# Will this change to a Trainium2 kernel pass its check?

The kernel runs 3 model parts in a row (fnetl, yuan, dsdec) on the 8 cores of one Trainium2 chip. It is written with Tile and Bass and kept as a source tree under src/, which a build step joins into one file. The check builds it, runs it in the instruction-level simulator with the race detector on, and compares the outputs with a reference. The source before the change passes.

## The change

~~~diff
--- a/src/common/constants.py
+++ b/src/common/constants.py
@@ -1,19 +1,19 @@
 import numpy as np
 from concourse import mybir
+from src.common.layout import vector
 from src.common.stream import Load
 COPY = mybir.ActivationFunctionType.Copy
 IDENT, TURN_Y, TURN_D, CAUSAL, BLOCKS = 0, 128, 256, 384, 512
 MASKED = -float(2**100)
 VECTORS = {}
 _COLUMNS = (
-    ("fnetl_g_a0", 8), ("fnetl_b_a0", 8), ("fnetl_b_m0up", 4), ("fnetl_b_m0down", 8), ("fnetl_g_b0", 8), ("fnetl_b_b0", 8),
-    ("yuan_g_a", 16), ("yuan_g_m", 16), ("dsdec_g_a", 16), ("dsdec_g_c", 4), ("dsdec_g_m", 16), ("dsdec_cos", 1), ("dsdec_sin", 1),
+    ("fnetl_g_a0", 8, 8), ("fnetl_b_a0", 8, 8), ("fnetl_b_m0up", 4, 4), ("fnetl_b_m0down", 8, 8), ("fnetl_g_b0", 8, 8), ("fnetl_b_b0", 8, 8),
+    ("yuan_g_a", 16, 8), ("yuan_g_m", 16, 8), ("dsdec_g_a", 16, 8), ("dsdec_g_m", 16, 8),
 )
 _at = 0
-for _name, _blocks in _COLUMNS:
-    VECTORS[_name] = (_at, _blocks)
+for _name, _blocks, _span in _COLUMNS:
+    VECTORS[_name] = (_at, _blocks, _span)
     _at += _blocks
-ROWS = _at
 def tables():
     t = np.zeros((128, 640), np.float32)
     t[:, :128] = np.eye(128)
@@ -26,22 +26,15 @@
         t[32 * b : 32 * b + 32, BLOCKS + b] = 1.0
     return t
 def vec(kit, name, first=0, count=None):
-    at, blocks = VECTORS[name]
-    return kit.arena["VEC"][:, at + first : at + first + (blocks if count is None else count)]
+    at, blocks, _ = VECTORS[name]
+    return kit.arena["VECB"][:, at + first : at + first + (blocks if count is None else count)]
+def vector_loads(kit, layer):
+    return [vector(kit, name, at, span) for name, (at, _, span) in VECTORS.items() if name.startswith(layer)]
 def start_tables(kit, engine):
-    a, ins, rows = kit.arena, kit.ins, kit.arena["VECR"]
+    a = kit.arena
     table = kit.nc.inline_tensor(tables(), name="tables")
     kit.stream.start(Load("IDF", a["IDF"], a["IDF"][:], table[:, 0:128]))
-    loads = [Load("TABF", a["TABF"], a["TABF"][:], table[:, 128:640])]
-    for name, (at, blocks) in VECTORS.items():
-        src = ins[name]
-        if name in ("dsdec_cos", "dsdec_sin"):
-            src = src[:, :].unsqueeze(1).to_broadcast([1, 4, 32])
-            dst = rows[at : at + 1, :].rearrange("a (r w) -> a r w", r=4)
-        else:
-            src, dst = src[:].rearrange("(r w) -> r w", w=128), rows[at : at + blocks, :]
-        loads.append(Load(name, rows, dst, src))
-    kit.stream.aside(engine, loads)
+    kit.stream.aside(engine, [Load("TABF", a["TABF"], a["TABF"][:], table[:, 128:640])])
 def cast_tables(kit):
     nc, dve, a, hold = kit.nc, kit.dve, kit.arena, kit.stream.hold
     hold(nc.vector, "IDF")
@@ -49,12 +42,7 @@
     nc.vector.memset(a["ONES_B"][:], 1.0)
     nc.vector.memset(a["EPS"][:], 1e-6)
     return identity
-def turn_vectors(kit, bank):
-    nc, pe, dve, a = kit.nc, kit.pe, kit.dve, kit.arena
-    kit.stream.hold(nc.vector, "TABF")
-    nc.vector.tensor_copy(a["CB"][:, 128:640], a["TABF"][:])
-    kit.stream.hold(nc.tensor, "TABF")
-    turned = a.bank(bank, ROWS, dtype=mybir.dt.bfloat16)
-    pe.hold(nc.vector, pe.tick(nc.tensor.transpose(turned, a["VECR"][:ROWS, :], a["CB"][:ROWS, :ROWS])))
-    return dve.tick(nc.vector.tensor_copy(a["VEC"][:, :ROWS], turned))
+def cast_rest(kit):
+    kit.stream.hold(kit.nc.vector, "TABF")
+    kit.dve.tick(kit.nc.vector.tensor_copy(kit.arena["CB"][:, 128:640], kit.arena["TABF"][:]))
 
--- /dev/null
+++ b/src/common/layout.py
@@ -0,0 +1,16 @@
+from src.common.stream import Load
+def cols(block, span=8, size=1024):
+    first = size * (block // span)
+    return slice(first + block % span, first + size, span)
+def load(kit, place, name, pieces=1, *, span=8, key=None):
+    a, src, out = kit.arena[place], kit.ins[name], []
+    for first in range(0, src.shape[0], 128 * span):
+        whole = src[first : first + 128 * span, :].rearrange("(p k) f -> p k f", k=span)
+        at, step = first // 128, span // pieces
+        out += [Load(key or place, a, a[:, at + i : at + i + step, :], whole[:, i : i + step, :]) for i in range(0, span, step)]
+    return out
+def vector(kit, name, at, span=8):
+    src, vecb = kit.ins[name], kit.arena["VECB"]
+    blocks = src.shape[0] // 128
+    return Load(name, vecb, vecb[:, at : at + blocks].rearrange("p (h k) -> p h k", k=span), src[:].rearrange("(h p k) -> p h k", p=128, k=span))
+
--- a/src/common/plan.py
+++ b/src/common/plan.py
@@ -14,7 +14,8 @@
     "CB": ("K", 0, (128, 640), bf),
     "ONES_B": ("K", 1280, (128, 128), bf),
     "IDF": ("K", 1536, (128, 128), f32),
-    "VEC": ("K", 2048, (128, 114), f32),
+    "VECB": ("K", 2048, (128, 108), bf),
+    "TURN3": ("K", 2272, (128, 2), bf),
     "EPS": ("K", 2528, (128, 1), f32),
     "COS2": ("K", 2560, (128, 320), bf),
     "SIN2": ("K", 3200, (128, 320), bf),
@@ -29,7 +30,6 @@
     "PT": ("C", 4160, (128, 8, 2, 80), bf),
     "XO": ("C", 6720, (128, 1024), bf),
     "TABF": ("C", 8768, (128, 512), f32),
-    "VECR": ("C", 11328, (128, 128), bf),
     "CSN": ("C", 11584, (128, 2, 3, 128), bf),
     "Y0R": ("C", 13120, (128, 1024), bf),
     "WU1": ("D", 0, (128, 8, 512), bf),
@@ -46,8 +46,7 @@
     "X1B1": ("E", 27520, (128, 4, 80), bf),
     "X1R": ("E", 28160, (128, 8, 80), f32),
     "H1": ("E", 30720, (128, 4, 640), bf),
-    "FOLD": ("H", 0, (128, 4, 256), f32),
-    "BAB": ("E", 21760, (128, 8), bf),
+    "FOLD": ("H", 0, (128, 4, 256), bf),
     "Y0T": ("E", 35840, (128, 8, 80), bf),
     "WG": ("A", 0, (128, 16, 688), bf),
     "WU": ("A", 22016, (128, 16, 688), bf),
--- a/src/dsdec/loads.py
+++ b/src/dsdec/loads.py
@@ -1,6 +1,6 @@
+from src.common import constants, layout
 from src.common.stream import Load
-from src.dsdec.config import HID, KC, KD, MINE, TILES
-from src.yuan.loads import halves
+from src.dsdec.config import HID, KC, MINE, TILES
 def cache(kit):
     a, ins, out = kit.arena, kit.ins, []
     for b in range(MINE):
@@ -8,12 +8,22 @@
         out += [Load("LAT", a["LAT"], a["LAT"][:, b, t : t + 4], whole[:, t : t + 4]) for t in (0, 4)]
     rot = ins["dsdec_rot_past"][:, :, :].rearrange("b (p t) c -> p b t c", t=TILES)
     return out + [Load("ROT", a["ROT"], a["ROT"][:], rot)]
+def angles(kit):
+    t, out = kit.arena["TURN3"], []
+    for c, name in enumerate(("dsdec_cos", "dsdec_sin")):
+        out += [Load("TURN3", t, t[32 * h : 32 * h + 32, c : c + 1], kit.ins[name][:, :].rearrange("o e -> e o")) for h in range(2)]
+    return out
+def latent(kit, place, name):
+    return Load(place, kit.arena[place], kit.arena[place][:], kit.ins[name][:, :, :].rearrange("(p k) h e -> p k (h e)", k=KC))
 def plan(kit):
-    a, ins, out = kit.arena, kit.ins, cache(kit)
-    for place, name in (("WUK", "dsdec_w_uk"), ("WUV", "dsdec_w_uv")):
-        out.append(Load(place, a[place], a[place][:], ins[name][:, :, :].rearrange("(k p) h e -> p k (h e)", k=KC)))
-    out += halves(kit, "WQ3", "dsdec_w_q", KD) + halves(kit, "WKV", "dsdec_w_kv", KD, 1) + halves(kit, "WO3", "dsdec_w_o", 2)
-    out += halves(kit, "WG3", "dsdec_w_gate", KD, 4) + halves(kit, "WU3", "dsdec_w_up", KD, 4)
+    a, ins, out = kit.arena, kit.ins, constants.vector_loads(kit, "dsdec") + angles(kit) + cache(kit)
+    out += [latent(kit, "WUK", "dsdec_w_uk"), latent(kit, "WUV", "dsdec_w_uv")]
+    out += layout.load(kit, "WQ3", "dsdec_w_q") + layout.load(kit, "WKV", "dsdec_w_kv")
+    src = ins["dsdec_w_o"]
+    out += [Load("WO3", a["WO3"], a["WO3"][:, h, :], src[128 * h : 128 * h + 128, :]) for h in range(2)]
+    gate, up = layout.load(kit, "WG3", "dsdec_w_gate", 2), layout.load(kit, "WU3", "dsdec_w_up", 2)
+    for pair in zip(gate, up):
+        out += pair
     wd, src = a["WD3"], ins["dsdec_w_down"]
     out += [Load("WD3", wd, wd[:, k, :], src[128 * k : 128 * k + 128, :]) for k in range(5)]
     return out + [Load("WD3", wd, wd[: HID - 640, 5, :], src[640:HID, :])]
--- a/src/dsdec/new_token.py
+++ b/src/dsdec/new_token.py
@@ -1,4 +1,5 @@
 from concourse import mybir
+from src.common.layout import cols
 from src.dsdec.config import DOWN, KC, LATENT, MINE
 ACTF, ALU, BF = mybir.ActivationFunctionType, mybir.AluOpType, mybir.dt.bfloat16
 def run(kit, rows_bank, turned_bank, key_bank):
@@ -18,7 +19,7 @@
     dve.hold(nc.tensor, dve.tick(nc.vector.scalar_tensor_tensor(lat, rows[:, :LATENT], rate, a["GCR"][:, :], ALU.mult, ALU.mult)))
     turned = a.bank(turned_bank, 4 * KC, dtype=BF)
     for k in range(KC):
-        nc.tensor.transpose(turned[:, 4 * k : 4 * k + 3], a["LNB"][:MINE, 128 * k : 128 * k + 128], ident[:MINE, :MINE])
+        nc.tensor.transpose(turned[:, 4 * k : 4 * k + 3], a["LNB"][:MINE, cols(k, KC, LATENT)], ident[:MINE, :MINE])
     key = a.bank(key_bank, MINE, rows=64)
     ins = nc.tensor.matmul(key, a["M3S"][:DOWN, :], a["GQ"][:DOWN, 7, 30:33], start=True, stop=True)
     pe.hold(nc.vector, pe.tick(ins))
--- a/src/dsdec/stage_attend.py
+++ b/src/dsdec/stage_attend.py
@@ -1,5 +1,6 @@
 from concourse import mybir
 from src.common.constants import BLOCKS
+from src.common.layout import cols
 from src.dsdec import new_token
 from src.dsdec.config import KC, MINE, SCALE, TILES
 ACTF, ALU, AX, BF = mybir.ActivationFunctionType, mybir.AluOpType, mybir.AxisListType, mybir.dt.bfloat16
@@ -95,7 +96,7 @@
         act.hold(nc.tensor, mixed)
         turned = a.bank(7, KC * ROWS, dtype=BF)
         for k in range(KC):
-            ins = nc.tensor.transpose(turned[:, ROWS * k : ROWS * k + ROWS], a["CTX"][:ROWS, 128 * k : 128 * k + 128], a["CB"][:ROWS, :ROWS])
+            ins = nc.tensor.transpose(turned[:, ROWS * k : ROWS * k + ROWS], a["CTX"][:ROWS, cols(k, KC, 128 * KC)], a["CB"][:ROWS, :ROWS])
         pe.hold(nc.vector, pe.tick(ins))
         out = a["CS"][:].rearrange("p s (k h) -> p s k h", h=2)
         src = turned.rearrange("p (k r) -> p k r", r=32)[:, :, 0:16].rearrange("p k (s h) -> p s k h", h=2)
--- a/src/dsdec/stage_cache.py
+++ b/src/dsdec/stage_cache.py
@@ -1,5 +1,6 @@
 from concourse import mybir
-from src.common.constants import IDENT, TURN_D, vec
+from src.common.constants import IDENT, TURN_D
+from src.common.layout import cols
 from src.dsdec.config import KC, TILES
 ALU, BF = mybir.AluOpType, mybir.dt.bfloat16
 def turn_tiles(kit, banks, jobs):
@@ -22,21 +23,21 @@
     with kit.section("dsdec_prepare") as s:
         nc.vector.memset(a["QP"][:], 0.0)
         nc.vector.memset(a["QS"][:], 0.0)
-        turn = nc.vector.tensor_scalar_mul(a["M3"][:64, 64:128], a["CB"][:64, TURN_D : TURN_D + 64], vec(kit, "dsdec_sin")[:64])
+        turn = nc.vector.tensor_scalar_mul(a["M3"][:64, 64:128], a["CB"][:64, TURN_D : TURN_D + 64], a["TURN3"][:64, 1:2])
         dve.tick(turn)
         dve.chain()
-        m3, cos = a["M3"][:64, 0:64], vec(kit, "dsdec_cos")[:64]
+        m3, cos = a["M3"][:64, 0:64], a["TURN3"][:64, 0:1]
         dve.tick(nc.vector.scalar_tensor_tensor(m3, a["CB"][:64, IDENT : IDENT + 64], cos, a["M3"][:64, 64:128], ALU.mult, ALU.add))
         jobs = [(a["WUKT"][:, h, :], [a["WUK"][:, k, 128 * h : 128 * h + 128] for k in range(KC)], 128) for h in range(2)]
         turn_tiles(kit, (0, 1, 2, 3), jobs + sequence_jobs(kit, 0))
         s.ends(pe, *a.get("WUK", "LAT", "ROT", "CB"))
         s.ends(act, *a.get("WUKT", "LATT", "ROTT"))
-        s.ends(dve, *a.get("WUKT", "LATT", "ROTT", "QP", "QS", "M3", "VEC"))
+        s.ends(dve, *a.get("WUKT", "LATT", "ROTT", "QP", "QS", "M3", "TURN3"))
         s.ends_all(pe, act, dve)
 def sequence_jobs(kit, b):
     a, jobs = kit.arena, []
     for k in range(KC):
-        tiles = [a["LAT"][:, b, t, 128 * k : 128 * k + 128] for t in range(TILES)]
+        tiles = [a["LAT"][:, b, t, cols(k, KC, 128 * KC)] for t in range(TILES)]
         jobs.append((a["LATT"][:, k, b, :], tiles, 128))
     return jobs + [(a["ROTT"][:64, b, :], [a["ROT"][:, b, t, :] for t in range(TILES)], 64)]
 def turn_sequence(kit, b):
--- a/src/dsdec/stage_ffn.py
+++ b/src/dsdec/stage_ffn.py
@@ -1,4 +1,5 @@
 from concourse import mybir
+from src.common.layout import cols
 from src.dsdec import small_norm
 from src.dsdec.config import B, FT, KD, LAST
 ACTF, MULT = mybir.ActivationFunctionType, mybir.AluOpType.mult
@@ -35,12 +36,12 @@
         for m in range(KD):
             for k, (first, count) in enumerate(FT):
                 ins = nc.tensor.matmul(
-                    out[:, m, :], a["WD3"][:count, k, 128 * m : 128 * m + 128], a["HID3"][:count, k, :], start=k == 0, stop=k == len(FT) - 1
+                    out[:, m, :], a["WD3"][:count, k, cols(m)], a["HID3"][:count, k, :], start=k == 0, stop=k == len(FT) - 1
                 )
         pe.hold(nc.scalar, pe.tick(ins))
         act.tick(nc.scalar.copy(a["FS"][:], out))
         s.ends(pe, *a.get("GX", "GO", "CB", "SQ3", "ONES_B", "H3T", "WG3", "WU3", "HID3", "WD3"))
         s.ends(act, *a.get("SQ3", "LNR", "EPS", "SG3", "FS"))
-        s.ends(dve, *a.get("X4", "HT3", "H3T", "LNR", "VEC", "SG3", "HID3"))
+        s.ends(dve, *a.get("X4", "HT3", "H3T", "LNR", "VECB", "SG3", "HID3"))
         s.ends_all(pe, act, dve)
 
--- a/src/dsdec/stage_finish.py
+++ b/src/dsdec/stage_finish.py
@@ -17,7 +17,8 @@
             line, engine = (dve, nc.vector) if half else (act, nc.scalar)
             copy = nc.vector.tensor_copy if half else nc.scalar.copy
             pe.hold(engine, pe.tick(ins))
-            line.tick(copy(a["Y2R"][:B, 1024 * half : 1024 * half + 1024], rows))
+            out = a["Y2R"][:B, 1024 * half : 1024 * half + 1024].rearrange("r (p m) -> r m p", m=8)
+            line.tick(copy(out, rows.rearrange("r (m p) -> r m p", m=8)))
         s.ends(pe, *a.get("GF", "CB", "Y2T"))
         s.ends(act, a["Y2R"])
         s.ends(dve, *a.get("X4", "Y2T", "Y2R"))
--- a/src/dsdec/stage_out.py
+++ b/src/dsdec/stage_out.py
@@ -1,3 +1,4 @@
+from src.common.layout import cols
 from src.dsdec.config import B, KC, KD
 def run(kit):
     nc, a, pe, act, dve = kit.nc, kit.arena, kit.pe, kit.act, kit.dve
@@ -15,7 +16,7 @@
         for m in range(KD):
             for head in range(2):
                 ins = nc.tensor.matmul(
-                    out[:, m, :], a["WO3"][:, head, 128 * m : 128 * m + 128], a["MX3"][:, head, :], start=head == 0, stop=head == 1
+                    out[:, m, :], a["WO3"][:, head, cols(m)], a["MX3"][:, head, :], start=head == 0, stop=head == 1
                 )
         pe.hold(nc.scalar, pe.tick(ins))
         act.tick(nc.scalar.copy(a["OS"][:], out))
--- a/src/dsdec/stage_queries.py
+++ b/src/dsdec/stage_queries.py
@@ -41,6 +41,6 @@
         act.tick(nc.scalar.copy(out, by_owner(turned)))
         s.ends(pe, *a.get("SQ3", "ONES_B", "H3T", "WQ3", "WKV", "WUKT", "QB", "M3"))
         s.ends(act, *a.get("GX", "SQ3", "LNR", "EPS", "QB", "QS"))
-        s.ends(dve, *a.get("GX", "HT3", "H3T", "LNR", "VEC", "QS"))
+        s.ends(dve, *a.get("GX", "HT3", "H3T", "LNR", "VECB", "QS"))
         s.ends_all(pe, act, dve)
 
--- a/src/fnetl/dft.py
+++ b/src/fnetl/dft.py
@@ -1,4 +1,5 @@
 from concourse import mybir
+from src.common.layout import cols
 from src.fnetl.config import KD, KT, ROWS
 BANK_OF = {m: (1 + m // 3, 160 * (m % 3)) for m in range(KD)}
 V_BANKS = (4, 5)
@@ -21,7 +22,7 @@
         for m in range(KD):
             bank, at = BANK_OF[m]
             ins = nc.tensor.matmul(
-                a.bank(bank, 160, at=at), a["X"][:, i, 128 * m : 128 * m + 128], ctt[:, i, :],
+                a.bank(bank, 160, at=at), a["X"][:, i, cols(m)], ctt[:, i, :],
                 start=i == 0 and m % 3 == 0, stop=i == KT - 1, skip_group_check=True,
             )
             if i == KT - 1 and (m % 3 == 2 or m == KD - 1):
@@ -44,18 +45,19 @@
         return a.bank(V_BANKS[m // 4], ROWS, at=ROWS * (m % 4))
     for m in range(KD):
         nc.tensor.matmul(
-            value(m), a["XO"][:80, 128 * m : 128 * m + 128], ident[:80, :80], start=m % 4 == 0, stop=False, skip_group_check=True
+            value(m), a["XO"][:80, cols(m)], ident[:80, :80], start=m % 4 == 0, stop=False, skip_group_check=True
         )
     for k in range(KD):
         if k % 3 == 0:
             line, count = ready[BANK_OF[k][0]]
             line.hold(nc.tensor, count)
         for c, place in enumerate(("CD", "SD")):
-            hold(nc.tensor, f"{place}{k}")
+            if k % 2 == 0:
+                hold(nc.tensor, f"{place}{k}")
             last = k == KD - 1 and c == 1
             for m in range(KD):
                 ins = nc.tensor.matmul(
-                    value(m), a[place][:, k, 128 * m : 128 * m + 128], pt[:, k, c, :], start=False, stop=last, skip_group_check=True
+                    value(m), a[place][:, k, cols(m)], pt[:, k, c, :], start=False, stop=last, skip_group_check=True
                 )
                 if last and m % 4 == 3:
                     pe.tick(ins)
--- a/src/fnetl/loads.py
+++ b/src/fnetl/loads.py
@@ -1,15 +1,14 @@
+from src.common import constants, layout
 from src.common.stream import Load
 from src.fnetl.config import KD, KF, KT
 def plan(kit):
     a, ins = kit.arena, kit.ins
     out = [Load(f"CT{c}", a["CT"], a["CT"][:80, c, :], ins[name][:, :]) for c, name in enumerate(("fnetl_cos_t", "fnetl_sin_t"))]
     out += [Load(f"X{i}", a["X"], a["X"][:, i, :], ins["fnetl_x"][128 * i : 128 * i + 128, :]) for i in range(KT)]
-    for k in range(KD):
+    for k in range(0, KD, 2):
         for place, name in (("CD", "fnetl_cos_d"), ("SD", "fnetl_sin_d")):
-            out.append(Load(f"{place}{k}", a[place], a[place][:, k, :], ins[name][128 * k : 128 * k + 128, :]))
-    for place, name, blocks in (("WU1", "fnetl_w_m0up", KD), ("WD1", "fnetl_w_m0down", KF)):
-        whole = ins[name][:, :].rearrange("(k p) f -> p k f", k=blocks)
-        for half in (slice(0, blocks // 2), slice(blocks // 2, blocks)):
-            out.append(Load(place, a[place], a[place][:, half, :], whole[:, half, :]))
-    return out
+            rows = ins[name][:, :].rearrange("(p k) f -> p k f", k=KD)
+            out.append(Load(f"{place}{k}", a[place], a[place][:, k : k + 2, :], rows[:, k : k + 2, :]))
+    out += layout.load(kit, "WU1", "fnetl_w_m0up", 2)
+    return out + layout.load(kit, "WD1", "fnetl_w_m0down", 2, span=KF)
 
--- a/src/fnetl/stage_ffn.py
+++ b/src/fnetl/stage_ffn.py
@@ -1,11 +1,14 @@
 from concourse import mybir
 from src.common import fold, norm
 from src.common.constants import vec
+from src.common.layout import cols
 from src.fnetl.config import KD, KF, ROWS
 from src.yuan.prepare import FoldHalves
 GELU, ALU = mybir.ActivationFunctionType.Gelu_apprx_tanh, mybir.AluOpType
 HALF = 4 * ROWS
 BIAS_BANK = 7
+def hidden(m):
+    return cols(m, KF, 128 * KF)
 def residual(kit):
     nc, a, dve, pool = kit.nc, kit.arena, kit.dve, kit.pool
     both = a["STAT"][:, 0:KD]
@@ -16,14 +19,10 @@
     pool.tick(nc.gpsimd.tensor_tensor(a["X1R"][:], a["X1R"][:], norm.along(both, ROWS), ALU.add))
 def hidden_bias(kit):
     nc, a, pe, dve = kit.nc, kit.arena, kit.pe, kit.dve
-    column, out = a["BAB"], a["STAT"][:, KD : KD + KF]
-    dve.hold(nc.tensor, dve.tick(nc.vector.tensor_copy(column[:], vec(kit, "fnetl_b_a0"))))
-    sums = a.bank(BIAS_BANK, KF)
+    column, out, sums = vec(kit, "fnetl_b_a0"), a["STAT"][:, KD : KD + KF], a.bank(BIAS_BANK, KF)
     for m in range(KF):
         for k in range(KD):
-            ins = nc.tensor.matmul(
-                sums[:, m : m + 1], a["WU1"][:, k, 128 * m : 128 * m + 128], column[:, k : k + 1], start=k == 0, stop=k == KD - 1
-            )
+            ins = nc.tensor.matmul(sums[:, m : m + 1], a["WU1"][:, k, hidden(m)], column[:, k : k + 1], start=k == 0, stop=k == KD - 1)
     pe.hold(nc.vector, pe.tick(ins))
     return dve.tick(nc.vector.tensor_tensor(out, sums, vec(kit, "fnetl_b_m0up"), ALU.add)), out
 def up(kit, bias_done, bias):
@@ -36,9 +35,11 @@
             for k in range(4):
                 for h in range(2):
                     ins = nc.tensor.matmul(
-                        a.bank(2 * m + h, HALF), a["WU1"][:, 4 * part + k, 128 * m : 128 * m + 128], got[:, 4 * h : 4 * h + 4, k, :],
+                        a.bank(2 * m + h, HALF), a["WU1"][:, 4 * part + k, hidden(m)], got[:, 4 * h : 4 * h + 4, k, :],
                         start=part == 0 and k == 0, stop=part == 1 and k == 3,
                     )
+            if part == 0 and m == 0:
+                pe.tick(ins)
             if part == 1:
                 pe.hold(nc.scalar, pe.tick(ins))
                 for h in range(2):
@@ -58,7 +59,7 @@
                 act.hold(nc.tensor, filled[k])
             for h, bank in enumerate(banks):
                 ins = nc.tensor.matmul(
-                    a.bank(bank, HALF), a["WD1"][:, k, 128 * m : 128 * m + 128], a["H1"][:, k, HALF * h : HALF * h + HALF],
+                    a.bank(bank, HALF), a["WD1"][:, k, cols(m)], a["H1"][:, k, HALF * h : HALF * h + HALF],
                     start=k == 0, stop=k == KF - 1,
                 )
         full = pe.tick(ins)
@@ -84,13 +85,16 @@
         nc.scalar.preload_act_table(GELU)
         filled = up(kit, bias_done, bias)
         kit.stream.feed(until="WV", after=(pe, 2))
-        kit.stream.feed(30)
-        s.ends(pe, *a.get("IN0", "IN1", "WU1", "BAB"))
-        halves = FoldHalves(kit, "WV")
-        down(kit, s, filled, halves.step)
+        kit.stream.feed(24)
+        s.ends(pe, *a.get("IN0", "IN1", "WU1"))
+        for place in ("WK", "WQ"):
+            halves = FoldHalves(kit, place)
+            for k in range(KD):
+                halves.step(k)
+        down(kit, s, filled, FoldHalves(kit, "WV").step)
         nc.scalar.preload_act_table_set(norm.TABLES)
-        s.ends(pe, *a.get("H1", "WD1"))
-        s.ends(act, *a.get("H1", "STAT", "WV", "FOLD", "VEC"))
-        s.ends(dve, *a.get("STAT", "VEC", "BAB", "WV", "FOLD"))
+        s.ends(pe, *a.get("H1", "WD1", "VECB"))
+        s.ends(act, *a.get("H1", "STAT"))
+        s.ends(dve, *a.get("STAT", "VECB", "WK", "WQ", "WV", "FOLD"))
         s.ends_all(pe, act, dve)
 
--- a/src/fnetl/stage_norm.py
+++ b/src/fnetl/stage_norm.py
@@ -28,9 +28,9 @@
         for m in range(KD):
             ins = nc.tensor.transpose(rows[:, 128 * m : 128 * m + 128], a["Y0T"][:, m, :], a["CB"][:, :128])
         pe.hold(nc.scalar, pe.tick(ins))
-        act.tick(nc.scalar.copy(a["Y0R"][:ROWS, :], rows))
+        act.tick(nc.scalar.copy(a["Y0R"][:ROWS, :].rearrange("r (p m) -> r m p", m=KD), rows.rearrange("r (m p) -> r m p", m=KD)))
         s.ends(pe, *a.get("CB", "IDF", "X1R", "IN0", "IN1", "VB", "SQ", "SQ2", "ONES_B", "Y0T"))
         s.ends(act, *a.get("VB", "VS", "CV", "SQ", "LNR", "Y0T", "Y0R", "EPS", "SQ2"))
-        s.ends(dve, *a.get("VB", "VS", "CV", "LNR", "Y0T", "VEC"))
+        s.ends(dve, *a.get("VB", "VS", "CV", "LNR", "Y0T", "VECB"))
         s.ends_all(pe, act, dve)
 
--- a/src/fnetl/stage_rows.py
+++ b/src/fnetl/stage_rows.py
@@ -7,10 +7,12 @@
     nc, a, pe, act, dve = kit.nc, kit.arena, kit.pe, kit.act, kit.dve
     with kit.section("fnetl_rows") as s:
         constants.start_tables(kit, nc.scalar)
-        kit.stream.feed(until="WQ")
+        kit.stream.aside(nc.scalar, constants.vector_loads(kit, "fnetl"))
+        kit.stream.feed(until="WD1")
         nc.scalar.preload_act_table_set(norm.TABLES)
         identity = constants.cast_tables(kit)
-        full = dft.own_sums(kit, identity, lambda: constants.turn_vectors(kit, 0))
+        full = dft.own_sums(kit, identity, lambda: constants.cast_rest(kit))
+        kit.stream.hold(nc.vector, "fnetl_g_a0")
         banks = [a.bank(b, 320) for b in dft.V_BANKS]
         dve.chain()
         count, rate = norm.centered(kit, full, banks, [a.bank(6, 80), a.bank(7, 80)], vec(kit, "fnetl_g_a0"))
@@ -20,8 +22,8 @@
             out = a[f"X1B{h}"]
             dve.tick(nc.vector.tensor_tensor(out[:], a["CV"][:, 4 * h : 4 * h + 4, :], norm.over(rate, 4), MULT))
             s.ends(dve, out)
-        s.ends(pe, *a.get("CB", "CT", "CTT", "X", "XO", "CD", "SD", "PT", "VECR", "VB", "SQ", "ONES_B"))
+        s.ends(pe, *a.get("CB", "CT", "CTT", "X", "XO", "CD", "SD", "PT", "VB", "SQ", "ONES_B"))
         s.ends(act, *a.get("PT", "VB", "VS", "CV", "SQ", "LNR", "EPS"))
-        s.ends(dve, *a.get("IDF", "CB", "TABF", "VEC", "ONES_B", "EPS", "CTT", "PT", "VB", "VS", "CV", "LNR"))
+        s.ends(dve, *a.get("IDF", "CB", "TABF", "VECB", "ONES_B", "EPS", "CTT", "PT", "VB", "VS", "CV", "LNR"))
         s.ends_all(pe, act, dve)
 
--- a/src/schedule.py
+++ b/src/schedule.py
@@ -38,7 +38,6 @@
     nc.scalar.dma_start(a["XO"][:80, :], kit.ins["fnetl_x"][bass.ds(row, fnetl_config.ROWS), :])
     stage_rows.run(kit)
     gather_halves(kit, "X1B")
-    prepare.fold_keys_and_queries(kit)
     stage_ffn.run(kit)
     scatter_parts(kit)
     stage_norm.run(kit)
--- a/src/yuan/loads.py
+++ b/src/yuan/loads.py
@@ -1,9 +1,6 @@
+from src.common import constants, layout
 from src.common.stream import Load
-from src.yuan.config import HID, KD
-def halves(kit, place, name, blocks, pieces=2):
-    a, whole = kit.arena[place], kit.ins[name][:, :].rearrange("(k p) f -> p k f", k=blocks)
-    step = blocks // pieces
-    return [Load(place, a, a[:, i : i + step, :], whole[:, i : i + step, :]) for i in range(0, blocks, step)]
+from src.yuan.config import HID
 def angles(kit):
     out, csn = [], kit.arena["CSN"]
     for c, name in enumerate(("yuan_cos", "yuan_sin")):
@@ -13,12 +10,17 @@
             out.append(Load("CSN", csn, csn[:80, c, 2, half], src[240:320, :]))
     return out
 def plan(kit):
-    qk = halves(kit, "WK", "yuan_w_k", KD) + halves(kit, "WQ", "yuan_w_q", KD)
-    out = qk + angles(kit) + halves(kit, "WV", "yuan_w_v", KD) + halves(kit, "WO", "yuan_w_o", 2)
-    gate, up = (halves(kit, place, name, KD, 4) for place, name in (("WG", "yuan_w_gate"), ("WU", "yuan_w_up")))
+    out = constants.vector_loads(kit, "yuan_g_a")
+    for place, name in (("WK", "yuan_w_k"), ("WQ", "yuan_w_q"), ("WV", "yuan_w_v")):
+        out += layout.load(kit, place, name)
+    out += angles(kit)
+    wo, src = kit.arena["WO"], kit.ins["yuan_w_o"]
+    out += [Load("WO", wo, wo[:, h, :], src[128 * h : 128 * h + 128, :]) for h in range(2)]
+    gate, up = layout.load(kit, "WG", "yuan_w_gate", 2), layout.load(kit, "WU", "yuan_w_up", 2)
     for pair in zip(gate, up):
         out += pair
-    a, src = kit.arena["WDN"], kit.ins["yuan_w_down"]
-    out += [Load("WDN", a, a[:, k, :], src[128 * k : 128 * k + 128, :]) for k in range(5)]
-    return out + [Load("WDN", a, a[: HID - 640, 5, :], src[640:HID, :])]
+    out += constants.vector_loads(kit, "yuan_g_m")
+    wd, src = kit.arena["WDN"], kit.ins["yuan_w_down"]
+    out += [Load("WDN", wd, wd[:, k, :], src[128 * k : 128 * k + 128, :]) for k in range(5)]
+    return out + [Load("WDN", wd, wd[: HID - 640, 5, :], src[640:HID, :])]
 
--- a/src/yuan/prepare.py
+++ b/src/yuan/prepare.py
@@ -5,27 +5,14 @@
 RING = 4
 class FoldHalves:
     def __init__(self, kit, place):
-        self.kit, self.w, self.added = kit, kit.arena[place], []
-        kit.stream.hold(kit.nc.scalar, place)
+        self.kit, self.w = kit, kit.arena[place]
+        kit.stream.hold(kit.nc.vector, place, "yuan_g_a")
     def step(self, k):
         kit, nc, w = self.kit, self.kit.nc, self.w
         gain, high = vec(kit, "yuan_g_a"), kit.arena["FOLD"][:, k % RING, :]
-        if k >= RING:
-            kit.dve.hold(nc.scalar, self.added[k - RING])
-        scaled = kit.act.tick(nc.scalar.mul(high, w[:, k + KZ, :], gain[:, k + KZ : k + KZ + 1]))
-        kit.act.hold(nc.vector, scaled)
-        low = nc.vector.scalar_tensor_tensor(w[:, k, :], w[:, k, :], gain[:, k : k + 1], high, ALU.mult, ALU.add)
-        self.added.append(kit.dve.tick(low))
-def fold_keys_and_queries(kit):
-    nc, a, act, dve = kit.nc, kit.arena, kit.act, kit.dve
-    with kit.section("yuan_fold") as s:
-        for place in ("WK", "WQ"):
-            halves = FoldHalves(kit, place)
-            for k in range(KZ):
-                halves.step(k)
-            dve.hold(nc.scalar)
-        s.ends(act, *a.get("WK", "WQ", "FOLD", "VEC"))
-        s.ends(dve, *a.get("WK", "WQ", "FOLD", "VEC"))
+        kit.dve.tick(nc.vector.tensor_scalar_mul(high, w[:, k + KZ, :], gain[:, k + KZ : k + KZ + 1]))
+        kit.dve.chain()
+        kit.dve.tick(nc.vector.scalar_tensor_tensor(w[:, k, :], w[:, k, :], gain[:, k : k + 1], high, ALU.mult, ALU.add))
 def turn_angles(kit, bank):
     nc, a, pe, dve = kit.nc, kit.arena, kit.pe, kit.dve
     with kit.section("yuan_angles") as s:
--- a/src/yuan/stage_attention.py
+++ b/src/yuan/stage_attention.py
@@ -1,18 +1,19 @@
 from src.common import evacuate
+from src.common.layout import cols
 from src.yuan import attend, project
 from src.yuan.config import KD, ROWS
 def run(kit):
     nc, a, pe, act, dve = kit.nc, kit.arena, kit.pe, kit.act, kit.dve
     with kit.section("yuan_attention") as s:
         turned, v_done = project.run(kit)
-        kit.stream.feed(64, after=(pe, 2))
+        kit.stream.feed(40, after=(pe, 2))
         s.ends(pe, *a.get("GZ", "GZC", "WK", "WQ", "WV"))
         s.ends(kit.pool, *a.get("GZ", "GZC"))
         mixed = attend.run(kit, turned, v_done)
         act.hold(nc.tensor, mixed[-1])
         def product(m, out):
             for h in range(2):
-                ins = nc.tensor.matmul(out, a["WO"][:, h, 128 * m : 128 * m + 128], a["MIX"][:, h, :], start=h == 0, stop=h == 1)
+                ins = nc.tensor.matmul(out, a["WO"][:, h, cols(m)], a["MIX"][:, h, :], start=h == 0, stop=h == 1)
             return ins
         evacuate.by_receiver(kit, s, KD, (0, 1, 2, 3, 5, 6), product, per_part=8, tokens=ROWS)
         s.ends(pe, *a.get("AB", "QK", "V", "P", "PTT", "MIX", "WO", "CB"))
--- a/src/yuan/stage_ffn.py
+++ b/src/yuan/stage_ffn.py
@@ -1,5 +1,6 @@
 from concourse import mybir
 from src.common import evacuate, norm
+from src.common.layout import cols
 from src.yuan.config import FT, KD, ROWS, T
 SILU, MULT = mybir.ActivationFunctionType.Silu, mybir.AluOpType.mult
 BANKS = ((0, 1), (2, 3), (4, 5), (6, 7))
@@ -19,7 +20,7 @@
             return ins
         for m in range(4):
             ins = products(m, 0)
-        kit.stream.feed(12, after=(pe, pe.tick(ins)))
+        kit.stream.feed(until="WO3", after=(pe, pe.tick(ins)))
         for m, (first, count) in enumerate(FT):
             if m >= 4:
                 dve.hold(nc.tensor, made[m - 4])
@@ -32,15 +33,15 @@
             n = act.tick(nc.scalar.activation(gated, a.bank(BANKS[m % 4][0], T, rows=count), SILU))
             act.hold(nc.vector, n)
             made.append(dve.tick(nc.vector.tensor_tensor(a["HID"][:count, m, :], gated, a.bank(BANKS[m % 4][1], T, rows=count), MULT)))
-            kit.stream.feed(8, after=(pe, full))
         s.ends(pe, *a.get("IN0", "IN1", "WG", "WU"))
+        kit.stream.feed(21, after=(pe, full))
         nc.scalar.preload_act_table_set(norm.TABLES)
         def product(m, out):
             for k, (first, count) in enumerate(FT):
                 if m == 0:
                     dve.hold(nc.tensor, made[k])
                 ins = nc.tensor.matmul(
-                    out, a["WDN"][:count, k, 128 * m : 128 * m + 128], a["HID"][:count, k, :], start=k == 0, stop=k == len(FT) - 1
+                    out, a["WDN"][:count, k, cols(m)], a["HID"][:count, k, :], start=k == 0, stop=k == len(FT) - 1
                 )
             return ins
         dve.hold(nc.tensor, made[2])
--- a/src/yuan/stage_finish.py
+++ b/src/yuan/stage_finish.py
@@ -18,7 +18,8 @@
             for j in range(KZ):
                 ins = nc.tensor.transpose(rows[:, 128 * j : 128 * j + 128], a["Y1T"][:, KZ * part + j, :], a["CB"][:, :128])
             pe.hold(nc.scalar, pe.tick(ins))
-            act.tick(nc.scalar.copy(a["Y1R"][:ROWS, 1024 * part : 1024 * part + 1024], rows))
+            out = a["Y1R"][:ROWS, 1024 * part : 1024 * part + 1024].rearrange("r (p m) -> r m p", m=KZ)
+            act.tick(nc.scalar.copy(out, rows.rearrange("r (m p) -> r m p", m=KZ)))
         s.ends(pe, *a.get("IN0", "IN1", "X2", "Y1T", "CB", "IDF"))
         s.ends(act, *a.get("Y1T", "Y1X", "Y1R"))
         s.ends(dve, *a.get("Y1T", "Y1X"))
--- a/src/yuan/stage_norm.py
+++ b/src/yuan/stage_norm.py
@@ -32,6 +32,6 @@
             s.ends(dve, out)
         s.ends(pe, *a.get("IN0", "IN1", "Y0T", "SQ2", "ONES_B", "CB"))
         s.ends(act, *a.get("SQ2", "LNR", "EPS"))
-        s.ends(dve, *a.get("X2", "HT", "LNR", "VEC"))
+        s.ends(dve, *a.get("X2", "HT", "LNR", "VECB"))
         s.ends_all(pe, act, dve)
 
~~~

## Review

The question is what stream.py does line by line: how loads are queued.

~~~text
$ grep -rnE . src/common/stream.py
1:from collections import namedtuple
2:RING = 8
3:Load = namedtuple("Load", "key target dst src")
4:Ticket = namedtuple("Ticket", "section sem value")
5:def kilobytes(load):
6:    return load.dst.free_nbytes() / 1024
7:class Stream:
8:    def __init__(self, tc):
9:        self.nc = tc.nc
10:        self.sems = [tc.alloc_semaphore(f"stream_{i}") for i in range(RING)]
11:        self.counts = [0] * RING
12:        self.turn = 0
13:        self.section = None
14:        self.pending, self.tickets = [], {}
15:        self.side, self.side_count = tc.alloc_semaphore("stream_side"), 0
16:    def enter(self, section):
17:        self.section, self.counts, self.side_count = section, [0] * RING, 0
18:    def plan(self, *lists):
19:        for loads in lists:
20:            self.pending += loads
21:    def feed(self, size=None, *, until=None, after=None):
22:        if after:
23:            after[0].hold(self.nc.sync, after[1])
24:        if until:
25:            size = sum(map(kilobytes, self.pending[: 1 + max(i for i, x in enumerate(self.pending) if x.key == until)]))
26:        while self.pending and size >= kilobytes(self.pending[0]) - 0.01:
27:            load = self.pending.pop(0)
28:            size -= kilobytes(load)
29:            self.start(load)
30:    def aside(self, engine, loads):
31:        for load in loads:
32:            engine.dma_start(load.dst, load.src).then_inc(self.side, 16)
33:        self.side_count += 16 * len(loads)
34:        for load in loads:
35:            self.section.at(self.side, self.side_count, (load.target,))
36:            self.tickets[load.key] = [Ticket(self.section, self.side, self.side_count)]
37:    def start(self, load):
38:        engine = self.nc.sync
39:        i = self.turn % RING
40:        self.turn += 1
(50 lines in all)
~~~

The question is where plan.py places each tile, at which offset, and who shares those bytes.

~~~text
$ cat -n src/common/plan.py | sed -n '1,80p'
1	from concourse import mybir
2	bf, f32 = mybir.dt.bfloat16, mybir.dt.float32
3	REGIONS = {
4	    "K": 7168,
5	    "A": 44032,
6	    "B": 32768,
7	    "C": 24576,
8	    "D": 16384,
9	    "F": 27648,
10	    "H": 14336,
11	    "E": 45056,
12	}
13	PLACES = {
14	    "CB": ("K", 0, (128, 640), bf),
15	    "ONES_B": ("K", 1280, (128, 128), bf),
16	    "IDF": ("K", 1536, (128, 128), f32),
17	    "VEC": ("K", 2048, (128, 114), f32),
18	    "EPS": ("K", 2528, (128, 1), f32),
19	    "COS2": ("K", 2560, (128, 320), bf),
20	    "SIN2": ("K", 3200, (128, 320), bf),
21	    "M3": ("K", 3840, (128, 128), bf),
22	    "STAT": ("K", 4096, (128, 64), f32),
23	    "LNR": ("K", 4352, (128, 160), f32),
24	    "X": ("A", 0, (128, 5, 1024), bf),
25	    "CD": ("A", 10240, (128, 8, 1024), bf),
26	    "SD": ("A", 26624, (128, 8, 1024), bf),
27	    "CT": ("C", 0, (128, 2, 640), bf),
28	    "CTT": ("C", 2560, (128, 5, 160), bf),
29	    "PT": ("C", 4160, (128, 8, 2, 80), bf),
30	    "XO": ("C", 6720, (128, 1024), bf),
31	    "TABF": ("C", 8768, (128, 512), f32),
32	    "VECR": ("C", 11328, (128, 128), bf),
33	    "CSN": ("C", 11584, (128, 2, 3, 128), bf),
34	    "Y0R": ("C", 13120, (128, 1024), bf),
35	    "WU1": ("D", 0, (128, 8, 512), bf),
36	    "WD1": ("D", 8192, (128, 4, 1024), bf),
37	    "OUT0": ("E", 0, (128, 8, 320), bf),
38	    "OUT1": ("E", 5120, (128, 8, 320), bf),
39	    "IN0": ("E", 10240, (128, 8, 320), bf),
40	    "IN1": ("E", 15360, (128, 8, 320), bf),
41	    "VS": ("E", 20480, (128, 8, 80), f32),
42	    "VB": ("E", 37120, (128, 8, 80), bf),
43	    "CV": ("E", 23040, (128, 8, 80), f32),
44	    "SQ": ("E", 25600, (128, 8, 80), bf),
45	    "X1B0": ("E", 26880, (128, 4, 80), bf),
46	    "X1B1": ("E", 27520, (128, 4, 80), bf),
47	    "X1R": ("E", 28160, (128, 8, 80), f32),
48	    "H1": ("E", 30720, (128, 4, 640), bf),
49	    "FOLD": ("H", 0, (128, 4, 256), f32),
50	    "BAB": ("E", 21760, (128, 8), bf),
51	    "Y0T": ("E", 35840, (128, 8, 80), bf),
52	    "WG": ("A", 0, (128, 16, 688), bf),
53	    "WU": ("A", 22016, (128, 16, 688), bf),
54	    "WQ": ("B", 0, (128, 16, 256), bf),
55	    "WK": ("B", 8192, (128, 16, 256), bf),
56	    "WV": ("B", 16384, (128, 16, 256), bf),
57	    "WO": ("B", 24576, (128, 2, 2048), bf),
58	    "WDN": ("C", 0, (128, 6, 2048), bf),
59	    "GZ": ("E", 10240, (128, 8, 320), bf),
60	    "GZC": ("E", 15360, (128, 8, 320), bf),
61	    "ZN": ("E", 20480, (128, 8, 40), bf),
62	    "AB": ("E", 21120, (128, 2, 2, 320), bf),
63	    "H2T0": ("E", 21120, (128, 8, 40), bf),
64	    "H2T1": ("E", 21760, (128, 8, 40), bf),
65	    "QK": ("E", 23680, (128, 4, 320), bf),
66	    "Y1T": ("E", 23680, (128, 16, 40), bf),
67	    "V": ("E", 26240, (128, 3, 256), bf),
68	    "P": ("E", 27776, (128, 2, 3, 320), bf),
69	    "HID": ("E", 27776, (128, 6, 320), bf),
70	    "Y1R": ("E", 27776, (128, 2048), bf),
71	    "PTT": ("E", 31616, (128, 2, 3, 320), bf),
72	    "SG": ("E", 31872, (128, 2, 320), f32),
73	    "MIX": ("E", 37120, (128, 2, 320), bf),
74	    "X2": ("E", 38400, (128, 16, 40), f32),
75	    "HT": ("E", 40960, (128, 16, 40), f32),
76	    "SQ2": ("E", 43520, (128, 16, 40), bf),
77	    "WG3": ("A", 0, (128, 16, 684), bf),
78	    "WU3": ("A", 21888, (128, 16, 684), bf),
79	    "LATT": ("B", 0, (128, 4, 3, 1024), bf),
80	    "ROTT": ("B", 24576, (128, 3, 1024), bf),
~~~

The table printed here is the one before the change, with VEC at 2048; the diff puts VECB at bytes 2048 to 2264 of region K and TURN3 from 2272, and EPS stays at 2528, so those three do not overlap. The earlier lines of stream.py ended at 40, with start() cut off after the turn counter is raised; aside() raises one shared side semaphore. The question is what lines 37 to 50 do for semaphores, section waits and hold().

~~~text
$ cat -n src/common/stream.py | sed -n '28,50p'
28	            size -= kilobytes(load)
29	            self.start(load)
30	    def aside(self, engine, loads):
31	        for load in loads:
32	            engine.dma_start(load.dst, load.src).then_inc(self.side, 16)
33	        self.side_count += 16 * len(loads)
34	        for load in loads:
35	            self.section.at(self.side, self.side_count, (load.target,))
36	            self.tickets[load.key] = [Ticket(self.section, self.side, self.side_count)]
37	    def start(self, load):
38	        engine = self.nc.sync
39	        i = self.turn % RING
40	        self.turn += 1
41	        if self.counts[i]:
42	            engine.wait_ge(self.sems[i], self.counts[i])
43	        engine.dma_start(load.dst, load.src).then_inc(self.sems[i], 16)
44	        self.counts[i] += 16
45	        self.section.at(self.sems[i], self.counts[i], (load.target,))
46	        self.tickets.setdefault(load.key, []).append(Ticket(self.section, self.sems[i], self.counts[i]))
47	    def hold(self, engine, *keys):
48	        for ticket in (t for key in keys for t in self.tickets[key]):
49	            if ticket.section is self.section:
50	                engine.wait_ge(ticket.sem, ticket.value)
~~~

Stream.hold waits where the ticket is of the current section. The question is in which order schedule.py plans the loads and enters the sections.

~~~text
$ cat -n src/schedule.py | sed -n '1,80p'
1	from concourse import bass, mybir
2	from src.common.kit import Kit
3	from src.dsdec import config as dsdec_config
4	from src.dsdec import loads as dsdec_loads
5	from src.dsdec import stage_attend, stage_cache, stage_out, stage_queries
6	from src.dsdec import stage_ffn as dsdec_ffn
7	from src.dsdec import stage_finish as dsdec_finish
8	from src.fnetl import config as fnetl_config
9	from src.fnetl import loads as fnetl_loads
10	from src.fnetl import stage_ffn, stage_norm, stage_rows
11	from src.yuan import config as yuan_config
12	from src.yuan import loads as yuan_loads
13	from src.yuan import prepare, stage_attention, stage_finish
14	from src.yuan import stage_ffn as yuan_ffn
15	from src.yuan import stage_norm as yuan_norm
16	def spec():
17	    return {**fnetl_config.SPEC, **yuan_config.SPEC, **dsdec_config.SPEC}
18	def flat(t):
19	    return t[:].rearrange("p m t -> p (m t)")
20	def run(tc, ins, outs):
21	    kit = Kit(tc, ins, outs)
22	    kit.stream.plan(fnetl_loads.plan(kit), yuan_loads.plan(kit), dsdec_loads.plan(kit))
23	    fnetl(kit)
24	    yuan(kit)
25	    dsdec(kit)
26	    assert not kit.stream.pending, kit.stream.pending[0].key
27	def gather_halves(kit, name):
28	    kit.exchange.gather(*((flat(kit.arena[f"{name}{part}"]), kit.arena[f"IN{part}"][:]) for part in range(2)))
29	def scatter_parts(kit):
30	    kit.exchange.scatter(*((kit.arena[f"OUT{part}"][:], kit.arena[f"IN{part}"][:]) for part in range(2)))
31	def send_rows(kit, rows, out, count, width):
32	    whole = kit.nc.dram_tensor(f"rows_{width}", [8 * count, width], mybir.dt.bfloat16)
33	    kit.exchange.gather((rows[:count, :], whole[:, :]), pattern="R p f -> S (R p) f")
34	    kit.nc.sync.dma_start(out[:, :], whole[:, :])
35	def fnetl(kit):
36	    nc, a = kit.nc, kit.arena
37	    row = nc.scalar.partition_id() * fnetl_config.ROWS
38	    nc.scalar.dma_start(a["XO"][:80, :], kit.ins["fnetl_x"][bass.ds(row, fnetl_config.ROWS), :])
39	    stage_rows.run(kit)
40	    gather_halves(kit, "X1B")
41	    prepare.fold_keys_and_queries(kit)
42	    stage_ffn.run(kit)
43	    scatter_parts(kit)
44	    stage_norm.run(kit)
45	def yuan(kit):
46	    a = kit.arena
47	    kit.exchange.gather((flat(a["ZN"]), a["GZ"][:]))
48	    prepare.turn_angles(kit, 0)
49	    send_rows(kit, a["Y0R"], kit.outs[0], 80, 1024)
50	    stage_attention.run(kit)
51	    scatter_parts(kit)
52	    yuan_norm.run(kit)
53	    gather_halves(kit, "H2T")
54	    yuan_ffn.run(kit)
55	    scatter_parts(kit)
56	    stage_cache.prepare_weights(kit)
57	    stage_finish.run(kit)
58	def dsdec(kit):
59	    nc, a, exchange = kit.nc, kit.arena, kit.exchange
60	    exchange.gather((flat(a["Y1X"]), a["GX"][:]))
61	    m3s_key_rows(kit)
62	    stage_cache.turn_sequence(kit, 1)
63	    send_rows(kit, a["Y1R"], kit.outs[1], 40, 2048)
64	    stage_queries.run(kit)
65	    exchange.scatter((a["QS"][:], a["GQ"][:]))
66	    stage_cache.turn_sequence(kit, 2)
67	    with kit.section("dsdec_weights"):
68	        kit.stream.feed(until="WD3")
69	    stage_attend.run(kit)
70	    exchange.scatter((a["CS"][:], a["GC"][:]))
71	    stage_out.run(kit)
72	    exchange.gather((flat(a["OS"]), a["GO"][:]))
73	    dsdec_ffn.run(kit)
74	    exchange.gather((flat(a["FS"]), a["GF"][:]))
75	    dsdec_finish.run(kit)
76	    nc.sync.dma_start(kit.outs[2][:, :], a["Y2R"][:24, :])
77	def m3s_key_rows(kit):
78	    nc, a = kit.nc, kit.arena
79	    nc.vector.memset(a["M3S"][:], 0.0)
80	    nc.scalar.dma_start(a["M3S"][8:72, :], a["M3"][:64, 0:64])
~~~

The change removes the yuan_fold section (line 41 here) and runs stage_ffn directly after gather_halves. The question is how the old fnetl/stage_ffn.py orders ticks and folds, for the pe count 2.

~~~text
$ cat -n src/fnetl/stage_ffn.py | sed -n '1,80p'
1	from concourse import mybir
2	from src.common import fold, norm
3	from src.common.constants import vec
4	from src.fnetl.config import KD, KF, ROWS
5	from src.yuan.prepare import FoldHalves
6	GELU, ALU = mybir.ActivationFunctionType.Gelu_apprx_tanh, mybir.AluOpType
7	HALF = 4 * ROWS
8	BIAS_BANK = 7
9	def residual(kit):
10	    nc, a, dve, pool = kit.nc, kit.arena, kit.dve, kit.pool
11	    both = a["STAT"][:, 0:KD]
12	    dve.hold(nc.gpsimd, dve.tick(nc.vector.tensor_tensor(both, vec(kit, "fnetl_b_a0"), vec(kit, "fnetl_b_m0down"), ALU.add)))
13	    rate = norm.over(a["LNR"][:, 80 : 80 + ROWS], KD)
14	    pool.tick(nc.gpsimd.tensor_tensor(a["X1R"][:], a["CV"][:], rate, ALU.mult))
15	    pool.chain()
16	    pool.tick(nc.gpsimd.tensor_tensor(a["X1R"][:], a["X1R"][:], norm.along(both, ROWS), ALU.add))
17	def hidden_bias(kit):
18	    nc, a, pe, dve = kit.nc, kit.arena, kit.pe, kit.dve
19	    column, out = a["BAB"], a["STAT"][:, KD : KD + KF]
20	    dve.hold(nc.tensor, dve.tick(nc.vector.tensor_copy(column[:], vec(kit, "fnetl_b_a0"))))
21	    sums = a.bank(BIAS_BANK, KF)
22	    for m in range(KF):
23	        for k in range(KD):
24	            ins = nc.tensor.matmul(
25	                sums[:, m : m + 1], a["WU1"][:, k, 128 * m : 128 * m + 128], column[:, k : k + 1], start=k == 0, stop=k == KD - 1
26	            )
27	    pe.hold(nc.vector, pe.tick(ins))
28	    return dve.tick(nc.vector.tensor_tensor(out, sums, vec(kit, "fnetl_b_m0up"), ALU.add)), out
29	def up(kit, bias_done, bias):
30	    nc, a, pe, act, dve = kit.nc, kit.arena, kit.pe, kit.act, kit.dve
31	    filled = []
32	    dve.hold(nc.tensor, bias_done)
33	    for part in range(2):
34	        got = a[f"IN{part}"][:].rearrange("p r (k t) -> p r k t", k=4)
35	        for m in range(KF):
36	            for k in range(4):
37	                for h in range(2):
38	                    ins = nc.tensor.matmul(
39	                        a.bank(2 * m + h, HALF), a["WU1"][:, 4 * part + k, 128 * m : 128 * m + 128], got[:, 4 * h : 4 * h + 4, k, :],
40	                        start=part == 0 and k == 0, stop=part == 1 and k == 3,
41	                    )
42	            if part == 1:
43	                pe.hold(nc.scalar, pe.tick(ins))
44	                for h in range(2):
45	                    ins = nc.scalar.activation(a["H1"][:, m, HALF * h : HALF * h + HALF], a.bank(2 * m + h, HALF), GELU, bias=bias[:, m : m + 1])
46	                filled.append(act.tick(ins))
47	    return filled
48	def down(kit, s, filled, fold_step):
49	    nc, a, pe, act, dve = kit.nc, kit.arena, kit.pe, kit.act, kit.dve
50	    free = []
51	    for m in range(KD):
52	        banks = (2 * m % 8, 2 * m % 8 + 1)
53	        if m >= 4:
54	            act.hold(nc.tensor, free[m - 4][0])
55	            dve.hold(nc.tensor, free[m - 4][1])
56	        for k in range(KF):
57	            if m == 0:
58	                act.hold(nc.tensor, filled[k])
59	            for h, bank in enumerate(banks):
60	                ins = nc.tensor.matmul(
61	                    a.bank(bank, HALF), a["WD1"][:, k, 128 * m : 128 * m + 128], a["H1"][:, k, HALF * h : HALF * h + HALF],
62	                    start=k == 0, stop=k == KF - 1,
63	                )
64	        full = pe.tick(ins)
65	        out = fold.part_view(kit, m // 4, 4)
66	        rows = [a.bank(bank, HALF).rearrange("p (s t) -> p s t", s=4) for bank in banks]
67	        pe.hold(nc.scalar, full)
68	        one = act.tick(nc.scalar.copy(out[:, 0:4, m % 4, :], rows[0]))
69	        pe.hold(nc.vector, full)
70	        two = dve.tick(nc.vector.tensor_copy(out[:, 4:8, m % 4, :], rows[1]))
71	        free.append((one, two))
72	        if m % 4 == 3:
73	            s.ends(act, a[f"OUT{m // 4}"])
74	            s.ends(dve, a[f"OUT{m // 4}"])
75	        if m < KD - 1:
76	            fold_step(m)
77	    fold_step(KD - 1)
78	def run(kit):
79	    nc, a, pe, act, dve, pool = kit.nc, kit.arena, kit.pe, kit.act, kit.dve, kit.pool
80	    with kit.section("fnetl_ffn") as s:
~~~

A hazard stands out: Stream.aside is now entered twice in fnetl_rows, so TABF's ticket is 16 on the side semaphore, while the vector loads raise it too. The question is what docs/ say on waits that several DMAs' increments can meet.

~~~text
$ grep -rnE '[Ss]emaphore race|different increments|in order of|same queue|one queue|FIFO|several DMAs|two DMAs' docs
(library or docs, not printed)
~~~

The docs grep pointed to 05-dma-engines.md line 152 on two DMAs in flight that share a semaphore. The question is what the lines around it say of that, and of the order within one ring.

~~~text
$ cat -n docs/trainium-docs/engines/05-dma-engines.md | sed -n '128,160p'
(library or docs, not printed)
~~~

05-dma-engines.md line 152 says that a wait for an earlier transfer's total can pass on a later transfer's partial increments. The question is what the old stage_rows.py and its feed show on the engine that issues the side loads, and whether any wait stands between the two aside entries.

~~~text
$ cat -n src/fnetl/stage_rows.py | sed -n '1,26p'
1	from concourse import mybir
2	from src.common import constants, norm
3	from src.common.constants import vec
4	from src.fnetl import dft
5	MULT = mybir.AluOpType.mult
6	def run(kit):
7	    nc, a, pe, act, dve = kit.nc, kit.arena, kit.pe, kit.act, kit.dve
8	    with kit.section("fnetl_rows") as s:
9	        constants.start_tables(kit, nc.scalar)
10	        kit.stream.feed(until="WQ")
11	        nc.scalar.preload_act_table_set(norm.TABLES)
12	        identity = constants.cast_tables(kit)
13	        full = dft.own_sums(kit, identity, lambda: constants.turn_vectors(kit, 0))
14	        banks = [a.bank(b, 320) for b in dft.V_BANKS]
15	        dve.chain()
16	        count, rate = norm.centered(kit, full, banks, [a.bank(6, 80), a.bank(7, 80)], vec(kit, "fnetl_g_a0"))
17	        act.hold(nc.vector, count)
18	        dve.chain()
19	        for h in range(2):
20	            out = a[f"X1B{h}"]
21	            dve.tick(nc.vector.tensor_tensor(out[:], a["CV"][:, 4 * h : 4 * h + 4, :], norm.over(rate, 4), MULT))
22	            s.ends(dve, out)
23	        s.ends(pe, *a.get("CB", "CT", "CTT", "X", "XO", "CD", "SD", "PT", "VECR", "VB", "SQ", "ONES_B"))
24	        s.ends(act, *a.get("PT", "VB", "VS", "CV", "SQ", "LNR", "EPS"))
25	        s.ends(dve, *a.get("IDF", "CB", "TABF", "VEC", "ONES_B", "EPS", "CTT", "PT", "VB", "VS", "CV", "LNR"))
26	        s.ends_all(pe, act, dve)
~~~

No wait stands between lines 9 and 10 of stage_rows.py, where the second aside would enter; the side loads all go on nc.scalar. The question is whether yuan/stage_ffn.py orders its reads of WDN after the moved feeds, and whether the count full covers the last reads of WG and WU before WG3 arrives.

~~~text
$ cat -n src/yuan/stage_ffn.py | sed -n '7,51p'
7	    nc, a, pe, act, dve = kit.nc, kit.arena, kit.pe, kit.act, kit.dve
8	    with kit.section("yuan_ffn") as s:
9	        parts = [a[f"IN{part}"][:].rearrange("p r (k t) -> p r k t", k=KD // 2) for part in range(2)]
10	        made = []
11	        def products(m, part):
12	            first, count = FT[m]
13	            for k in range(KD // 2):
14	                for bank, name in zip(BANKS[m % 4], ("WG", "WU")):
15	                    ins = nc.tensor.matmul(
16	                        a.bank(bank, T, rows=count), a[name][:, KD // 2 * part + k, first : first + count], parts[part][:, :, k, :],
17	                        start=part == 0 and k == 0, stop=part == 1 and k == KD // 2 - 1,
18	                    )
19	            return ins
20	        for m in range(4):
21	            ins = products(m, 0)
22	        kit.stream.feed(12, after=(pe, pe.tick(ins)))
23	        for m, (first, count) in enumerate(FT):
24	            if m >= 4:
25	                dve.hold(nc.tensor, made[m - 4])
26	                products(m, 0)
27	            full = pe.tick(products(m, 1))
28	            pe.hold(nc.scalar, full)
29	            if m >= 2:
30	                dve.hold(nc.scalar, made[m - 2])
31	            gated = a["SG"][:count, m % 2, :]
32	            n = act.tick(nc.scalar.activation(gated, a.bank(BANKS[m % 4][0], T, rows=count), SILU))
33	            act.hold(nc.vector, n)
34	            made.append(dve.tick(nc.vector.tensor_tensor(a["HID"][:count, m, :], gated, a.bank(BANKS[m % 4][1], T, rows=count), MULT)))
35	            kit.stream.feed(8, after=(pe, full))
36	        s.ends(pe, *a.get("IN0", "IN1", "WG", "WU"))
37	        nc.scalar.preload_act_table_set(norm.TABLES)
38	        def product(m, out):
39	            for k, (first, count) in enumerate(FT):
40	                if m == 0:
41	                    dve.hold(nc.tensor, made[k])
42	                ins = nc.tensor.matmul(
43	                    out, a["WDN"][:count, k, 128 * m : 128 * m + 128], a["HID"][:count, k, :], start=k == 0, stop=k == len(FT) - 1
44	                )
45	            return ins
46	        dve.hold(nc.tensor, made[2])
47	        evacuate.by_receiver(kit, s, KD, (4, 5, 6, 7, 0, 1, 2, 3), product, per_part=8, tokens=ROWS)
48	        s.ends(pe, *a.get("HID", "WDN"))
49	        s.ends(act, a["SG"])
50	        s.ends(dve, *a.get("SG", "HID"))
51	        s.ends_all(pe, act, dve)
~~~

Stage lines showed no WDN wait on PE. The question is whether lines 78 to 95 of fnetl/stage_ffn.py put hidden_bias first, so that PE count 2 is met by the added tick.

~~~text
$ cat -n src/fnetl/stage_ffn.py | sed -n '78,95p'
78	def run(kit):
79	    nc, a, pe, act, dve, pool = kit.nc, kit.arena, kit.pe, kit.act, kit.dve, kit.pool
80	    with kit.section("fnetl_ffn") as s:
81	        residual(kit)
82	        s.ends(pool, *a.get("X1R", "CV", "STAT", "LNR"))
83	        bias_done, bias = hidden_bias(kit)
84	        nc.scalar.preload_act_table(GELU)
85	        filled = up(kit, bias_done, bias)
86	        kit.stream.feed(until="WV", after=(pe, 2))
87	        kit.stream.feed(30)
88	        s.ends(pe, *a.get("IN0", "IN1", "WU1", "BAB"))
89	        halves = FoldHalves(kit, "WV")
90	        down(kit, s, filled, halves.step)
91	        nc.scalar.preload_act_table_set(norm.TABLES)
92	        s.ends(pe, *a.get("H1", "WD1"))
93	        s.ends(act, *a.get("H1", "STAT", "WV", "FOLD", "VEC"))
94	        s.ends(dve, *a.get("STAT", "VEC", "BAB", "WV", "FOLD"))
95	        s.ends_all(pe, act, dve)
~~~

PE count 2 follows hidden_bias. The detector's rule for one issuing queue is open. Two hazards fire on the lines read: TABF's wait for 16 on the shared side semaphore in fnetl_rows, and WDN reads in yuan_ffn without a hold on that key. The first runs much earlier. Does the check report it?

## Verdict

1. The change turns the single aside of start_tables into two in fnetl_rows: TABF alone, then six fnetl vectors, all on nc.scalar.
2. Before, Stream.aside (stream.py lines 30 to 36) gave TABF and all vectors one ticket, the total of the whole batch, so every increment was needed.
3. Now TABF's ticket is 16 and the vectors' is 16 + 6 * 16 = 112 on the same semaphore. Nothing waits between the batches. cast_rest waits on the vector engine for 16, which partial increments of the vector loads can also meet. 05-dma-engines.md line 152 describes exactly this failure. It weighs most, because fnetl_rows runs first. That the detector reports it for transfers of one queue is likely; no line read settles it.
4. WDN is a second hazard. The feed of 24 likely ends after two 5.375 KB pieces of WG and WU; six remain, 32.25 KB, so the feed of 40 reaches one 4 KB piece of WDN. The others start inside yuan_ffn, whose products (stage_ffn.py lines 38 to 45) hold only on made: a data race, but later.
5. PE count 2 is met by the added tick after hidden_bias: no deadlock there. VECB, TURN3 and EPS do not overlap in plan.py. WG3 waits for the last full count.

Forecast: semaphore race.

## The check

~~~text
tile_stack_fnetl_yuan_dsdec.py: 40 modules, 1539 lines
E   concourse.bass_interp.WorkerRaceCondition: Worker process crashed during simulation: 1 (exit code 1), 2 (exit code 1), 3 (exit code 1), 4 (exit code 1), 5 (exit code 1), 6 (exit code 1), 7 (exit code 1), 8 (exit code 1)
E   Worker 1 raised bass_rust.SemaphoreRace: DVE (I-248) waits for semaphore $113 stream_side >= 16, which can be met by Activation (I-129) (incremented it to 16) and also by Activation (I-135) (incremented it to 112): on hardware the wait may pass after either.
E   (The other workers' errors are in this exception's `raised`, and on stderr.)
1 failed
~~~

## Finding the cause

The check showed the predicted semaphore race: DVE I-248 waits for stream_side >= 16, which increments to 16 and to 112 can meet. The question is which calls of aside, feed and hold the changed source has, for the exact lines and for the WDN wait.

~~~text
$ grep -rnE 'aside|\.feed\(|stream\.hold|hold\(nc\.[a-z]+, f?"|WDN' src
src/schedule.py:67:        kit.stream.feed(until="WD3")
src/common/stream.py:30:    def aside(self, engine, loads):
src/common/constants.py:37:    kit.stream.aside(engine, [Load("TABF", a["TABF"], a["TABF"][:], table[:, 128:640])])
src/common/constants.py:39:    nc, dve, a, hold = kit.nc, kit.dve, kit.arena, kit.stream.hold
src/common/constants.py:40:    hold(nc.vector, "IDF")
src/common/constants.py:46:    kit.stream.hold(kit.nc.vector, "TABF")
src/common/plan.py:57:    "WDN": ("C", 0, (128, 6, 2048), bf),
src/fnetl/stage_rows.py:10:        kit.stream.aside(nc.scalar, constants.vector_loads(kit, "fnetl"))
src/fnetl/stage_rows.py:11:        kit.stream.feed(until="WD1")
src/fnetl/stage_rows.py:15:        kit.stream.hold(nc.vector, "fnetl_g_a0")
src/fnetl/stage_ffn.py:87:        kit.stream.feed(until="WV", after=(pe, 2))
src/fnetl/stage_ffn.py:88:        kit.stream.feed(24)
src/fnetl/dft.py:7:    nc, a, pe, act, dve, hold = kit.nc, kit.arena, kit.pe, kit.act, kit.dve, kit.stream.hold
src/fnetl/dft.py:10:    hold(nc.tensor, "CT0", "CT1")
src/fnetl/dft.py:21:        hold(nc.tensor, f"X{i}")
src/fnetl/dft.py:56:                hold(nc.tensor, f"{place}{k}")
src/yuan/stage_ffn.py:23:        kit.stream.feed(until="WO3", after=(pe, pe.tick(ins)))
src/yuan/stage_ffn.py:37:        kit.stream.feed(21, after=(pe, full))
src/yuan/stage_ffn.py:44:                    out, a["WDN"][:count, k, cols(m)], a["HID"][:count, k, :], start=k == 0, stop=k == len(FT) - 1
src/yuan/stage_ffn.py:49:        s.ends(pe, *a.get("HID", "WDN"))
src/yuan/stage_attention.py:9:        kit.stream.feed(40, after=(pe, 2))
src/yuan/prepare.py:9:        kit.stream.hold(kit.nc.vector, place, "yuan_g_a")
src/yuan/loads.py:23:    wd, src = kit.arena["WDN"], kit.ins["yuan_w_down"]
src/yuan/loads.py:24:    out += [Load("WDN", wd, wd[:, k, :], src[128 * k : 128 * k + 128, :]) for k in range(5)]
src/yuan/loads.py:25:    return out + [Load("WDN", wd, wd[: HID - 640, 5, :], src[640:HID, :])]
~~~

The question is how the lines of the changed constants.py stand.

~~~text
$ cat -n src/common/constants.py | sed -n '26,48p'
26	        t[32 * b : 32 * b + 32, BLOCKS + b] = 1.0
27	    return t
28	def vec(kit, name, first=0, count=None):
29	    at, blocks, _ = VECTORS[name]
30	    return kit.arena["VECB"][:, at + first : at + first + (blocks if count is None else count)]
31	def vector_loads(kit, layer):
32	    return [vector(kit, name, at, span) for name, (at, _, span) in VECTORS.items() if name.startswith(layer)]
33	def start_tables(kit, engine):
34	    a = kit.arena
35	    table = kit.nc.inline_tensor(tables(), name="tables")
36	    kit.stream.start(Load("IDF", a["IDF"], a["IDF"][:], table[:, 0:128]))
37	    kit.stream.aside(engine, [Load("TABF", a["TABF"], a["TABF"][:], table[:, 128:640])])
38	def cast_tables(kit):
39	    nc, dve, a, hold = kit.nc, kit.dve, kit.arena, kit.stream.hold
40	    hold(nc.vector, "IDF")
41	    identity = dve.tick(nc.vector.tensor_copy(a["CB"][:, :128], a["IDF"][:]))
42	    nc.vector.memset(a["ONES_B"][:], 1.0)
43	    nc.vector.memset(a["EPS"][:], 1e-6)
44	    return identity
45	def cast_rest(kit):
46	    kit.stream.hold(kit.nc.vector, "TABF")
47	    kit.dve.tick(kit.nc.vector.tensor_copy(kit.arena["CB"][:, 128:640], kit.arena["TABF"][:]))
~~~

The question is how the changed yuan/loads.py plans CSN, WO, WG, WU and WDN, so that the sizes that decide which WDN pieces precede yuan_ffn are known.

~~~text
$ grep -rnE . src/yuan/loads.py
1:from src.common import constants, layout
2:from src.common.stream import Load
3:from src.yuan.config import HID
4:def angles(kit):
5:    out, csn = [], kit.arena["CSN"]
6:    for c, name in enumerate(("yuan_cos", "yuan_sin")):
7:        src = kit.ins[name]
8:        for half in (slice(0, 64), slice(64, 128)):
9:            out.append(Load("CSN", csn, csn[:120, c, 0:2, half], src[0:240, :].rearrange("(i p) e -> p i e", i=2)))
10:            out.append(Load("CSN", csn, csn[:80, c, 2, half], src[240:320, :]))
11:    return out
12:def plan(kit):
13:    out = constants.vector_loads(kit, "yuan_g_a")
14:    for place, name in (("WK", "yuan_w_k"), ("WQ", "yuan_w_q"), ("WV", "yuan_w_v")):
15:        out += layout.load(kit, place, name)
16:    out += angles(kit)
17:    wo, src = kit.arena["WO"], kit.ins["yuan_w_o"]
18:    out += [Load("WO", wo, wo[:, h, :], src[128 * h : 128 * h + 128, :]) for h in range(2)]
19:    gate, up = layout.load(kit, "WG", "yuan_w_gate", 2), layout.load(kit, "WU", "yuan_w_up", 2)
20:    for pair in zip(gate, up):
21:        out += pair
22:    out += constants.vector_loads(kit, "yuan_g_m")
23:    wd, src = kit.arena["WDN"], kit.ins["yuan_w_down"]
24:    out += [Load("WDN", wd, wd[:, k, :], src[128 * k : 128 * k + 128, :]) for k in range(5)]
25:    return out + [Load("WDN", wd, wd[: HID - 640, 5, :], src[640:HID, :])]
~~~

The question is whether evacuate.by_receiver holds the tensor engine on anything that covers the WDN loads started within yuan_ffn.

~~~text
$ grep -rnE . src/common/evacuate.py
1:from src.common import fold
2:def by_receiver(kit, s, blocks, banks, product, *, per_part, tokens):
3:    nc, a, pe = kit.nc, kit.arena, kit.pe
4:    left = []
5:    for m in range(blocks):
6:        bank = banks[m % len(banks)]
7:        if m >= len(banks):
8:            line, count = left[m - len(banks)]
9:            line.hold(nc.tensor, count)
10:        out = a.bank(bank, 8 * tokens)
11:        ins = product(m, out)
12:        line, engine = (kit.dve, nc.vector) if m % 2 else (kit.act, nc.scalar)
13:        copy = nc.vector.tensor_copy if m % 2 else nc.scalar.copy
14:        pe.hold(engine, pe.tick(ins))
15:        part = fold.part_view(kit, m // per_part, per_part)
16:        left.append((line, line.tick(copy(part[:, :, m % per_part, :], out.rearrange("p (s t) -> p s t", s=8)))))
17:        if m % per_part == per_part - 1:
18:            s.ends(kit.act, a[f"OUT{m // per_part}"])
19:            s.ends(kit.dve, a[f"OUT{m // per_part}"])
~~~

The evacuate and loads lines showed no hold that covers WDN inside yuan_ffn, so that hazard stays likely. constants.py line 37 and stage_rows.py line 10 are the two batches in the message. Does one batch, with one total for every side ticket, cure the race on stream_side?

The message names DVE I-248, which waits for stream_side >= 16 while Activation I-129 raises it to 16 and I-135 raises it to 112. Line 37 of constants.py starts TABF in an aside of its own, so its ticket is 16. Line 10 of stage_rows.py, which the change added, then starts six fnetl vectors on the same semaphore: 16 + 6 * 16 = 112. No wait lies between the batches, so cast_rest (constants.py line 46) waits for 16 while all seven transfers may be in flight, and partial increments of the later ones can meet that count before TABF has landed. Before the change one aside took all side loads, and every ticket held the batch's total.

~~~diff
--- a/src/common/constants.py
+++ b/src/common/constants.py
@@ -34,7 +34,7 @@
     a = kit.arena
     table = kit.nc.inline_tensor(tables(), name="tables")
     kit.stream.start(Load("IDF", a["IDF"], a["IDF"][:], table[:, 0:128]))
-    kit.stream.aside(engine, [Load("TABF", a["TABF"], a["TABF"][:], table[:, 128:640])])
+    kit.stream.aside(engine, [Load("TABF", a["TABF"], a["TABF"][:], table[:, 128:640])] + vector_loads(kit, "fnetl"))
 def cast_tables(kit):
     nc, dve, a, hold = kit.nc, kit.dve, kit.arena, kit.stream.hold
     hold(nc.vector, "IDF")
--- a/src/fnetl/stage_rows.py
+++ b/src/fnetl/stage_rows.py
@@ -7,7 +7,6 @@
     nc, a, pe, act, dve = kit.nc, kit.arena, kit.pe, kit.act, kit.dve
     with kit.section("fnetl_rows") as s:
         constants.start_tables(kit, nc.scalar)
-        kit.stream.aside(nc.scalar, constants.vector_loads(kit, "fnetl"))
         kit.stream.feed(until="WD1")
         nc.scalar.preload_act_table_set(norm.TABLES)
         identity = constants.cast_tables(kit)
~~~

The race on stream_side should go: TABF and the six vectors share the ticket 112, which needs every increment. The whole check likely still fails, with a data race on WDN: yuan_ffn starts WDN pieces and its tensor engine products read them without a hold on that key.

~~~text
tile_stack_fnetl_yuan_dsdec.py: 40 modules, 1538 lines
E   concourse.bass_interp.WorkerRaceCondition: Worker process crashed during simulation: 1 (exit code 1), 2 (exit code 1), 3 (exit code 1), 4 (exit code 1), 5 (exit code 1), 6 (exit code 1), 7 (exit code 1), 8 (exit code 1)
E   Worker 1 raised bass_rust.RaceCondition: Single-core race (core 0)
E   READ(timed_kernel/WDN_108) without proper synchronization with prior op WRITE(timed_kernel/WDN_108) that updates stream_7 to 96, but this READ only waited on stream_7 >= 80. The prior op is SDMA packets on HWDGE queue of SP (qSPDynamicHW) engines 0,1,2,3,4,5,6,7,8,9,10,11,12,13,14,15 (#48 on engine 0).
E   Prior Instruction I-1470 :  SP DMACopy wait:S[stream_6]>=96 out=[dt.bfloat16@timed_kernel/WDN_108_set+2048:[[12288, 128], [1, 2048]]] in=[dt.bfloat16@yuan_w_down_set+262144:[[2048, 128], [1, 2048]]] queue=qSPDynamicHW mode=Copy oob_is_err=True cce_op=AluOpType.bypass single_packet=False ant_dge_precooked=True  update:S[stream_7]+=16 layer=timed_kernel
E   Current Instruction I-1686 :  PE Matmult wait:S[line_dve]>=129 out=[dt.float32@bank4_set:[[512, 128], [1, 320]]] in=[dt.bfloat16@timed_kernel/HID_1534_set+320:[[1920, 128], [1, 320]], dt.bfloat16@timed_kernel/WDN_108_set+2048:[[12288, 128], [8, 128]]] start_tensor_calc=False stop_tensor_calc=False tile_size=(128, 128) tile_position=(0, 0)  layer=timed_kernel
E   Prior WRITE AP: PhysicalAccessPattern(ap=[[12288, 128], [1, 2048]], offset=2048, dtype=dt.bfloat16, dynamic_ap_info=None, memref='timed_kernel/WDN_108', memsetref='timed_kernel/WDN_108_set', shape_register=None, bass_ap=None)
E   Current READ AP: PhysicalAccessPattern(ap=[[12288, 128], [8, 128]], offset=2048, dtype=dt.bfloat16, dynamic_ap_info=None, memref='timed_kernel/WDN_108', memsetref='timed_kernel/WDN_108_set', shape_register=None, bass_ap=None)
E   Shadow view of prior WRITE:969
E   Shadow view of current READ:1113
E   Prior Instruction Traceback:
E     File "test_sim_stack_fnetl_yuan_dsdec.py", line 1161, in test_tile_stack_fnetl_yuan_dsdec
E       _rtest()
E     File "test_sim_stack_fnetl_yuan_dsdec.py", line 867, in test_tile_stack_fnetl_yuan_dsdec
E       _ret = tile_stack_fnetl_yuan_dsdec_kernel(tc, ins, outs)
E     File "src/main.py:5, in tile_stack_fnetl_yuan_dsdec_kernel
E       schedule__run(tc, ins, outs)
E     File "src/schedule.py:24, in schedule__run
E       schedule__yuan(kit)
E     File "src/schedule.py:53, in schedule__yuan
E       yuan_stage_ffn__run(kit)
E     File "src/yuan/stage_ffn.py:23, in yuan_stage_ffn__run
E       kit.stream.feed(until="WO3", after=(pe, pe.tick(ins)))
E     File "src/common/stream.py:29, in feed
E       self.start(load)
E     File "src/common/stream.py:43, in start
E       engine.dma_start(load.dst, load.src).then_inc(self.sems[i], 16)
E   Current Instruction Traceback:
E     File "test_sim_stack_fnetl_yuan_dsdec.py", line 1161, in test_tile_stack_fnetl_yuan_dsdec
E       _rtest()
E     File "test_sim_stack_fnetl_yuan_dsdec.py", line 867, in test_tile_stack_fnetl_yuan_dsdec
E       _ret = tile_stack_fnetl_yuan_dsdec_kernel(tc, ins, outs)
E     File "src/main.py:5, in tile_stack_fnetl_yuan_dsdec_kernel
E       schedule__run(tc, ins, outs)
E     File "src/schedule.py:24, in schedule__run
E       schedule__yuan(kit)
E     File "src/schedule.py:53, in schedule__yuan
E       yuan_stage_ffn__run(kit)
E     File "src/yuan/stage_ffn.py:48, in yuan_stage_ffn__run
E       common_evacuate__by_receiver(kit, s, yuan_config__KD, (4, 5, 6, 7, 0, 1, 2, 3), product, per_part=8, tokens=yuan_config__ROWS)
E     File "src/common/evacuate.py:11, in common_evacuate__by_receiver
...
E     File "src/yuan/stage_ffn.py:43, in product
E       ins = nc.tensor.matmul(
E   caused by RuntimeError: in instruction I-1686: OpDebugInfo(OpDebugInfoData { op_name: None, tensorizer_id: None, filename: Some("tile_stack_fnetl_yuan_dsdec.py"), lineno: Some(1405), bass_funcname: Some("yuan_stage_ffn__run.<locals>.product"), kernel_name: Some("test_tile_stack_fnetl_yuan_dsdec:timed_kernel"), 
E   (The other workers' errors are in this exception's `raised`, and on stderr.)
1 failed
~~~

The race on stream_side is gone, and the forecast data race on WDN came: PE I-1686 reads WDN block 1, which SP I-1470 writes, and PE had waited for 80 instead of 96 on stream_7. Does a hold of the tensor engine on the WDN tickets cure it?

The message names a read of WDN by PE I-1686 (offset 2048, block 1) against the transfer I-1470, which raises stream_7 to 96; PE has waited for 80. The transfer starts in yuan_ffn at line 23 of stage_ffn.py, feed(until="WO3"). The change cut the feed in stage_attention.py from 64 to 40: six pieces of WG and WU, 6 * 5.375 = 32.25 KB, and yuan_g_m leave room for one 4 KB piece of WDN, so five pieces now start inside yuan_ffn. Before, the larger feed lay in the earlier section, and Tile ordered across the section's edge. Between two instructions of the same section's body Tile puts no wait of its own, and product (lines 40 to 46) holds on made alone.

~~~diff
--- a/src/yuan/stage_ffn.py
+++ b/src/yuan/stage_ffn.py
@@ -44,6 +44,7 @@
                     out, a["WDN"][:count, k, cols(m)], a["HID"][:count, k, :], start=k == 0, stop=k == len(FT) - 1
                 )
             return ins
+        kit.stream.hold(nc.tensor, "WDN")
         dve.hold(nc.tensor, made[2])
         evacuate.by_receiver(kit, s, KD, (4, 5, 6, 7, 0, 1, 2, 3), product, per_part=8, tokens=ROWS)
         s.ends(pe, *a.get("HID", "WDN"))
~~~

The tensor engine waits for the five WDN tickets of yuan_ffn before its first product, so the race on WDN should go. The transfers wait for an earlier tensor tick, so no cycle arises. The check likely passes; later dsdec sections have not yet been seen to run.

~~~text
tile_stack_fnetl_yuan_dsdec.py: 40 modules, 1539 lines
Relative error of output 0 in the simulator: 2.732e-03
Relative error of output 1 in the simulator: 6.245e-03
Relative error of output 2 in the simulator: 6.803e-03
1 passed
~~~

The fix was run again with one part left out at a time (lines of the changed kernel):
- src/common/constants.py:37: needed; without it: E   KeyError: 'fnetl_g_a0'
- src/fnetl/stage_rows.py:10: needed; without it: E   concourse.bass_interp.WorkerRaceCondition: Worker process crashed during simulation: 1 (exit code 1), 2 (exit code 1), 3 (exit code 1), 4 (exit code 1), 5 (exit code 1), 6 (exit code 1), 7 (exit c
- src/yuan/stage_ffn.py:47: needed; without it: E   concourse.bass_interp.WorkerRaceCondition: Worker process crashed during simulation: 1 (exit code 1), 2 (exit code 1), 3 (exit code 1), 4 (exit code 1), 5 (exit code 1), 6 (exit code 1), 7 (exit c

## Why

Two waits fell short. In fnetl_rows, constants.py line 37 started TABF in one aside and stage_rows.py line 10 the six fnetl vectors in a second, both on stream_side. TABF's ticket was 16, and the first run reported a SemaphoreRace: the increments to 16 and to 112 can both meet DVE's wait. One batch with ticket 112 removed that report. The next run gave a RaceCondition: feed(until="WO3") in yuan/stage_ffn.py starts a WDN transfer raising stream_7 to 96, and the PE read had waited for 80. With a hold of PE on "WDN" the check passed. The runs do not isolate the cut from feed(64) to feed(40). In these runs TABF's wait failed at part of the side loads' total and held at the full total, and reading WDN pieces started in the same section failed unheld and passed held.

Read before the verdict: src/common/plan.py:1-80, src/common/stream.py:28-50, src/schedule.py:1-80, src/fnetl/stage_ffn.py:1-80, docs/trainium-docs/engines/05-dma-engines.md:128-160, src/fnetl/stage_rows.py:1-26, src/yuan/stage_ffn.py:7-51, src/fnetl/stage_ffn.py:78-95.
